# Will this change to a Trainium2 kernel pass its check?

The kernel runs 3 model parts in a row (bitnet, griffin, tinyllama) on the 8 cores of one Trainium2 chip. It is written with Tile and Bass and kept as a source tree under src/, which a build step joins into one file. The check builds it, runs it in the instruction-level simulator with the race detector on, and compares the outputs with a reference. The source before the change passes.

## The change

~~~diff
--- a/src/bitnet/ffn.py
+++ b/src/bitnet/ffn.py
@@ -61,8 +61,7 @@
     for i in range(3):
         ex.gather(gathered[i][:], jobs[i].tiles[3][:])
     mine = jobs[3].tiles[3][:REST]
-    ex.gather(gathered[3][0:REST, 1:9, :], mine)
-    ex.gather(gathered[3][REST_AT:REST_ROWS, 0:8, :], mine)
+    ex.gather_all([(gathered[3][0:REST, 1:9, :], mine), (gathered[3][REST_AT:REST_ROWS, 0:8, :], mine)])
 def down(k, chunks, weights, x1, done):
     y = []
     def finish(i):
--- a/src/bitnet/layer.py
+++ b/src/bitnet/layer.py
@@ -20,7 +20,6 @@
     prepare(k)
     table = angles.load_angles(k)
     angles.double(k, table)
-    k.last_head = load_last_head(k)
     return x, gain, table, mask
 def turned_input(k, x, gain):
     k.sums = k.tile("b_ss")
@@ -39,26 +38,23 @@
     return tables, rope.finish(tables), qkv.turn_values(k, 0, vT, rstd)
 def attention(k, hT, rstd, table, mask):
     w, last, chunks = k.stream, [k.tile(f"b_{n}4T") for n in "kv"], [k.tile(f"b_mix{i}") for i in range(3)]
-    with exchange(k, last) as ex:
+    last_head, share = load_last_head(k), slice(0, 2 * qkv.KV_SHARE)
+    with exchange(k, [*last, *chunks], 4) as ex:
         tables, keys, values = pair_keys_values(k, hT, rstd, table)
-        rope0 = qkv.query(k, 0, hT, w["b_wq"])
-        share = qkv.project_all(k, "kv", hT, k.last_head, slice(0, 2 * qkv.KV_SHARE))
-        query0 = rope0.finish(tables, k.nc.vector)
+        half_tables, k.mask, half = angles.half_tables(k, tables), attend.half_mask(k, mask), k.tile("b_hT_half")
+        embed.take_half(k, half[:], hT)
+        query0 = qkv.query(k, 0, hT, w["b_wq"]).finish(tables, k.nc.vector)
+        rope1 = qkv.query(k, 1, hT, w["b_wq"])
+        rows0 = attend.Rows(k, 0, attend.scores(k, 0, query0, keys))
+        share = qkv.project_all(k, "kv", hT, last_head, share)
+        query1 = rope1.finish(tables)
         qkv.send_last_head(k, ex, share, last)
-    banks0 = attend.scores(k, 0, query0, keys)
-    half_tables, k.mask, half = angles.half_tables(k, tables), attend.half_mask(k, mask), k.tile("b_hT_half")
-    embed.take_half(k, half[:], hT)
-    rows0 = attend.Rows(k, 0, banks0).normalized()
-    with exchange(k, chunks) as ex:
-        rope1 = qkv.query(k, 1, hT, w["b_wq"])
-        query1 = rope1.finish(tables)
-        turned0 = attend.turn(k, 0, rows0)
+        turned0 = attend.turn(k, 0, rows0.normalized())
         rope2 = qkv.query(k, 2, half, w["b_wq"])
-        last_rope = qkv.Rope(k, 1, "b_kT1", last[0], in_psum=False)
         ex.gather(chunks[0][:], attend.mix(k, 0, turned0, values)[:])
         rows1 = attend.Rows(k, 1, attend.scores(k, 1, query1, keys))
         query2 = rope2.finish(half_tables)
-        last_keys = last_rope.finish(tables)
+        last_keys = qkv.Rope(k, 1, "b_kT1", last[0], in_psum=False).finish(tables)
         rows1 = rows1.normalized()
         banks2 = attend.scores(k, 2, query2, last_keys)
         turned1 = attend.turn(k, 1, rows1)
@@ -75,7 +71,7 @@
     hidden = [k.tile(f"b_hid{i}") for i in range(4)]
     ffn.clear_rests(k, hidden)
     keep_warm(k, 2.5)
-    with exchange(k, hidden, 5) as ex:
+    with exchange(k, hidden) as ex:
         rstd = Rstd(k, "b_n2", handover.rows, D, power=1)
         ffn.up(k, ex, hidden, handover.chunks, rstd, w["b_wg"], w["b_wu"], rest)
     w.window(IN_DOWN, hidden[1][:, 0, :])
--- a/src/bitnet/qkv.py
+++ b/src/bitnet/qkv.py
@@ -11,8 +11,7 @@
 def send_last_head(k, ex, ps, gathered):
     mine = k.tile("b_kv4_mine")
     evacuate(k, mine[:], ps, engine="act")
-    for i, out in enumerate(gathered):
-        ex.gather(out[:], mine[i * KV_SHARE : (i + 1) * KV_SHARE, :], GATHER_ROWS)
+    ex.gather_all([(out[:], mine[i * KV_SHARE : (i + 1) * KV_SHARE, :]) for i, out in enumerate(gathered)], GATHER_ROWS)
 def turn_values(k, i, vT, rstd):
     out, ps = k.tile(f"b_v{i}"), k.arena.half("vt")
     for t, (t0, n) in enumerate(TOKENS):
--- a/src/common/exchange.py
+++ b/src/common/exchange.py
@@ -12,11 +12,14 @@
     def _next(self):
         self.used += 1
         return self.cc.sems[self.used - 1]
-    def gather(self, dst, src, pattern=GATHER, **sizes):
-        sem = self._next()
-        inc = self.cc.remote_dma_broadcast_einops(dst, src, remote_sem=sem, repeat=pattern, sizes=sizes or None)
-        self.k.tc.add_to_no_dep_group(SENDS, self.cc.last_trigger.ins)
-        self.cc.wait_inc(sem, inc, acquire=[dst])
+    def gather(self, dst, src, pattern=GATHER):
+        self.gather_all([(dst, src)], pattern)
+    def gather_all(self, pairs, pattern=GATHER):
+        sem, inc = self._next(), 0
+        for dst, src in pairs:
+            inc += self.cc.remote_dma_broadcast_einops(dst, src, remote_sem=sem, repeat=pattern)
+            self.k.tc.add_to_no_dep_group(SENDS, self.cc.last_trigger.ins)
+        self.cc.wait_inc(sem, inc, acquire=[dst for dst, _ in pairs])
     def to_first(self, whole, pairs):
         sem, pool = self._next(), [mybir.EngineType.Pool]
         for arm in self.k.tc.SwitchCoreId(pool):
--- a/src/common/stream.py
+++ b/src/common/stream.py
@@ -37,7 +37,9 @@
             weight.step = weight.tiles[0].shape[1]
     def window(self, n, after=None, sent=None):
         if sent is not None:
-            self.k.nc.sync.dma_start(out=self.k.arena.made[sent][0:1, 0:8], in_=self.k.zeros[0:1, 0:8])
+            tile = self.k.arena.made[sent]
+            at = (slice(0, 1), *[0] * (len(tile.shape) - 2), slice(0, 8))
+            self.k.nc.sync.dma_start(out=tile[at], in_=self.k.zeros[0:1, 0:8])
         if after is not None:
             tile = self.k.tile(f"landed{n}")
             reads_gathered(self.k, self.k.nc.sync.dma_start(out=tile[:], in_=after[0:1, 0:8]))
--- a/src/griffin/layer.py
+++ b/src/griffin/layer.py
@@ -5,7 +5,7 @@
 from src.common.warm import keep_warm
 from src.griffin import branches, ffn, gates
 from src.griffin.config import D
-from src.windows import IN_GATES, IN_OUT, IN_PROJECT, IN_UP2
+from src.windows import IN_DOWN2, IN_GATES, IN_OUT, IN_PROJECT, IN_UP2
 def run(k, y0, handover, rates, conv, last_output, send_next):
     w, x = k.stream, [y0[i][:, 0:256] for i in range(2)]
     gathered = [k.tile(f"g_u{i}") for i in range(2)]
@@ -15,13 +15,12 @@
     with exchange(k, gathered) as ex:
         rstd = Rstd(k, "g_n1", handover.rows, D)
         own_u, side = branches.branches(k, ex, gathered, handover.chunks, rstd, w["g_wu"], w["g_wy"], conv)
-    with exchange(k, last_output.rest, stream="outputs") as ex:
-        last_output.send(ex)
     w.window(IN_GATES, gathered[0][:, 0, :])
     gates.load_table(k, 0, AF.Exp)
-    last_output.turn(0)
     z = [k.tile(f"g_z{i}") for i in range(2)]
-    with exchange(k, z) as ex:
+    with exchange(k, [*z, *last_output.rest]) as ex:
+        last_output.send(ex)
+        last_output.turn(0)
         gates.recurrence(k, ex, z, gathered, w["g_wr"], w["g_wi"], own_u, side, rates)
     w.window(IN_OUT, z[0][:, 0, :])
     last_output.turn(1)
@@ -35,11 +34,12 @@
     with exchange(k, hidden) as ex:
         started = ffn.start_up(k, handover.chunks, Rstd(k, "g_n2", handover.rows, D), w["g_wg"], w["g_wup"])
         ffn.finish_up(k, ex, hidden, handover.chunks, started, w["g_wup"])
-    w.window(IN_PROJECT, hidden[2][:, 0, :])
+    w.window(IN_DOWN2, hidden[1][:, 0, :])
     gathered = k.tile("t_x")
     keep_warm(k, 3.0)
     with exchange(k, [gathered]) as ex:
         y = ffn.down(k, hidden, w["g_wd"], x1)
         send_next(ex, gathered, y)
+    w.window(IN_PROJECT, sent="t_x_mine")
     return y, gathered
 
--- a/src/tinyllama/attend.py
+++ b/src/tinyllama/attend.py
@@ -68,11 +68,10 @@
             dst = out[g * HEAD : (g + 1) * HEAD, :, parity::2]
             evacuate(k, dst, src.rearrange("p a h -> p h a"))
     return out
-def attend(k, ex, gathered, roped, v, blocks, kT, weights, meanwhile):
+def attend(k, ex, gathered, roped, v, blocks, kT, weights):
     v_row = k.tile("t_v_row")
     k.stream.issue(v_row, [(v_row[:].rearrange("o b e -> o (b e)"), v[:])], [v])
     place_queries(k, roped, blocks, kT)
-    meanwhile()
     past = arrange(k, weights["t_vp_raw"], "t_vp")
     banks = [scores(k, t, blocks, kT) for t in range(2)]
     rows = [softmax(k, t, banks[t]) for t in range(2)]
--- a/src/tinyllama/layer.py
+++ b/src/tinyllama/layer.py
@@ -9,7 +9,8 @@
         arranged = lambda: cache.arrange(k, w["t_kp_raw"], "t_kp")
         roped, v, past = qkv.queries_key_value(k, x, w, tables, arranged)
         kT = cache.turn_keys(k, past)
-        attend.attend(k, ex, mixed, roped, v, blocks, kT, w, lambda: send_out(ex))
+        attend.attend(k, ex, mixed, roped, v, blocks, kT, w)
+        send_out(ex)
         store_outs()
         keep_warm(k, 3.5)
         wo.output_projection(k, ex, mixed, w["t_wo"], residual, every)
--- a/src/windows.py
+++ b/src/windows.py
@@ -1,4 +1,4 @@
-START, AFTER_MIX, IN_UP, IN_DOWN, IN_BRANCHES, IN_GATES, IN_OUT, IN_UP2, IN_PROJECT = range(9)
+START, AFTER_MIX, IN_UP, IN_DOWN, IN_BRANCHES, IN_GATES, IN_OUT, IN_UP2, IN_DOWN2, IN_PROJECT = range(10)
 WINDOWS = [
     ["b_wk", "b_wv", "b_wq", "b_wo", "b_wg"],
     ["b_wu:3"],
@@ -8,7 +8,8 @@
     ["g_wi:1", "g_wo", "g_wg:3"],
     ["g_wg:1", "g_wup:1"],
     ["g_wup:3", "g_wd"],
-    ["t_wk", "t_wv", "t_wq", "t_kp_raw", "t_vp_raw", "t_wo"],
+    ["t_wk", "t_wv", "t_wq:1"],
+    ["t_wq:1", "t_kp_raw", "t_vp_raw", "t_wo"],
 ]
-LANDED = range(IN_UP, len(WINDOWS))
+LANDED = range(IN_UP, IN_PROJECT)
 
~~~

## Review

The diff merges several exchanges, adds gather_all with one semaphore for two broadcasts, and changes the exchange count arguments 4 and 5. How does src/common/exchange.py allot semaphores, and what does the exchange context do with its tile list and count?

~~~text
$ cat -n src/common/exchange.py | sed -n '1,70p'
1	from contextlib import contextmanager
2	from concourse.replica_groups import get_cc_xor_peer_info
3	from concourse import mybir
4	from src.common.base import GROUP, RANKS
5	GATHER = "R p c -> S p R c"
6	GATHER_TOKENS = "R p t c -> S p t R c"
7	GATHER_ROWS = "R p c -> S (R p) c"
8	SENDS = "sends"
9	class Exchange:
10	    def __init__(self, k, cc):
11	        self.k, self.cc, self.used = k, cc, 0
12	    def _next(self):
13	        self.used += 1
14	        return self.cc.sems[self.used - 1]
15	    def gather(self, dst, src, pattern=GATHER, **sizes):
16	        sem = self._next()
17	        inc = self.cc.remote_dma_broadcast_einops(dst, src, remote_sem=sem, repeat=pattern, sizes=sizes or None)
18	        self.k.tc.add_to_no_dep_group(SENDS, self.cc.last_trigger.ins)
19	        self.cc.wait_inc(sem, inc, acquire=[dst])
20	    def to_first(self, whole, pairs):
21	        sem, pool = self._next(), [mybir.EngineType.Pool]
22	        for arm in self.k.tc.SwitchCoreId(pool):
23	            rank = arm.logical % RANKS
24	            if rank:
25	                to = get_cc_xor_peer_info(arm.logical, rank, node_id_4=arm.node_id_4)
26	                for slot, source in pairs:
27	                    self.cc.remote_dma(
28	                        slot(rank),
29	                        source,
30	                        remote_sem=sem,
31	                        pid=to.peer_pid,
32	                        routing_id=to.peer_routing_id,
33	                        dma_engine_mask=to.peer_dma_mask,
34	                    )
35	            else:
36	                self.cc.wait_entry_barrier(synchronizes=[whole])
37	                peers = (get_cc_xor_peer_info(arm.logical + r, r, node_id_4=arm.node_id_4) for r in range(1, RANKS))
38	                engines = sum(bin(peer.peer_dma_mask).count("1") for peer in peers)
39	                self.cc.wait_inc(sem, engines * len(pairs), acquire=[whole])
40	def reads_gathered(k, inst):
41	    k.tc.declare_no_dep(inst.ins, group=SENDS, reason="the arrivals cover the data")
42	    return inst
43	@contextmanager
44	def exchange(k, outs, gathers=None, stream=None):
45	    if stream is None:
46	        k.exchanges += 1
47	        stream = "ab"[k.exchanges % 2]
48	    with k.tc.collective(replica_groups=GROUP, shared_outs=[o[:] for o in outs], sems=gathers or len(outs), stream=stream) as cc:
49	        yield Exchange(k, cc)
~~~

Lines 12 to 19 take one semaphore per gather; lines 45 to 48 alternate streams a and b and size the pool by gathers or len(outs). The diff merges two exchanges in bitnet/layer.py and moves load_last_head. What follows on each side of the merged exchange?

~~~text
$ cat -n src/bitnet/layer.py | sed -n '1,80p'
1	from src.bitnet import angles, attend, embed, ffn, qkv, wo
2	from src.bitnet.config import D, SCALE
3	from src.bitnet.weights import load_last_head
4	from src.common.base import OP
5	from src.common.consts import Consts
6	from src.common.exchange import exchange
7	from src.common.handover import HandOver
8	from src.common.kernel import Rank
9	from src.common.norms import Rstd
10	from src.common.warm import keep_warm, prepare
11	from src.windows import AFTER_MIX, IN_BRANCHES, IN_DOWN, IN_UP, START
12	def load(k, after_input):
13	    x, gain = embed.load_input(k)
14	    after_input()
15	    k.rank = Rank(k.nc.sync)
16	    k.stream.window(START)
17	    k.rank_dve = Rank(k.nc.vector)
18	    k.consts = Consts(k)
19	    mask = attend.make_mask(k)
20	    prepare(k)
21	    table = angles.load_angles(k)
22	    angles.double(k, table)
23	    k.last_head = load_last_head(k)
24	    return x, gain, table, mask
25	def turned_input(k, x, gain):
26	    k.sums = k.tile("b_ss")
27	    embed.squares(k, x, 0, "act")
28	    embed.squares(k, x, 1, "dve")
29	    hT = embed.turn_input(k, x, gain)
30	    embed.squares(k, x, 2, "act")
31	    return hT, embed.norm(k)
32	def pair_keys_values(k, hT, rstd, table):
33	    w, vT = k.stream, k.tile("b_vT")
34	    rope = qkv.Rope(k, 0, "b_kT0", qkv.project_all(k, "kv", hT, w["b_wk"]))
35	    k.nc.scalar.copy(vT[:], qkv.project_all(k, "kv", hT, w["b_wv"]))
36	    k.scaled_sign = k.tile("b_scaled_sign")
37	    k.nc.vector.tensor_scalar(k.scaled_sign[:], k.consts.sign[:], SCALE**0.5, None, op0=OP.mult)
38	    tables = angles.turn_angles(k, table, embed.spread_norm(k, rstd))
39	    return tables, rope.finish(tables), qkv.turn_values(k, 0, vT, rstd)
40	def attention(k, hT, rstd, table, mask):
41	    w, last, chunks = k.stream, [k.tile(f"b_{n}4T") for n in "kv"], [k.tile(f"b_mix{i}") for i in range(3)]
42	    with exchange(k, last) as ex:
43	        tables, keys, values = pair_keys_values(k, hT, rstd, table)
44	        rope0 = qkv.query(k, 0, hT, w["b_wq"])
45	        share = qkv.project_all(k, "kv", hT, k.last_head, slice(0, 2 * qkv.KV_SHARE))
46	        query0 = rope0.finish(tables, k.nc.vector)
47	        qkv.send_last_head(k, ex, share, last)
48	    banks0 = attend.scores(k, 0, query0, keys)
49	    half_tables, k.mask, half = angles.half_tables(k, tables), attend.half_mask(k, mask), k.tile("b_hT_half")
50	    embed.take_half(k, half[:], hT)
51	    rows0 = attend.Rows(k, 0, banks0).normalized()
52	    with exchange(k, chunks) as ex:
53	        rope1 = qkv.query(k, 1, hT, w["b_wq"])
54	        query1 = rope1.finish(tables)
55	        turned0 = attend.turn(k, 0, rows0)
56	        rope2 = qkv.query(k, 2, half, w["b_wq"])
57	        last_rope = qkv.Rope(k, 1, "b_kT1", last[0], in_psum=False)
58	        ex.gather(chunks[0][:], attend.mix(k, 0, turned0, values)[:])
59	        rows1 = attend.Rows(k, 1, attend.scores(k, 1, query1, keys))
60	        query2 = rope2.finish(half_tables)
61	        last_keys = last_rope.finish(tables)
62	        rows1 = rows1.normalized()
63	        banks2 = attend.scores(k, 2, query2, last_keys)
64	        turned1 = attend.turn(k, 1, rows1)
65	        rows2 = attend.Rows(k, 2, banks2)
66	        ex.gather(chunks[1][:], attend.mix(k, 1, turned1, values)[:])
67	        last_values = qkv.turn_values(k, 1, last[1], rstd)
68	        turned2 = attend.turn(k, 2, rows2.normalized())
69	        ex.gather(chunks[2][:].rearrange("p a (b t) -> p (a b) t", b=2), attend.mix(k, 2, turned2, last_values)[:])
70	    return chunks
71	def feed_forward(k, x1, handover, meanwhile):
72	    w = k.stream
73	    rest = ffn.rest_weights(k, w["b_wg"], w["b_wu"])
74	    meanwhile()
75	    hidden = [k.tile(f"b_hid{i}") for i in range(4)]
76	    ffn.clear_rests(k, hidden)
77	    keep_warm(k, 2.5)
78	    with exchange(k, hidden, 5) as ex:
79	        rstd = Rstd(k, "b_n2", handover.rows, D, power=1)
80	        ffn.up(k, ex, hidden, handover.chunks, rstd, w["b_wg"], w["b_wu"], rest)
~~~

Lines 44 to 58 hold three queries, the last-head share and scores; the diff interleaves them anew, but those lines do not show placement or what load_last_head writes. Hazards: PSUM bank reuse, SBUF tile overlap, exchange stream parity, gather count. Where are b_hT_half, b_kv4_mine, b_mix and related names placed, and where are banks taken?

~~~text
$ grep -rnE 'b_hT_half|b_kv4|b_mix|b_[kv]4T|b_last|load_last_head|arena\.|b_hT"|b_scores|b_kT1|t_x_mine' src
src/griffin/gates.py:37:    outputs = [Output(k.arena.bank("ri")[:, 0:T], w, c) for w in (wr, wi) for c in OWN_COLUMNS]
src/griffin/result.py:7:        ps = k.arena.half("y")
src/griffin/ffn.py:11:    outputs = [Output(k.arena.bank("go")[:, 0:T], weights, OWN_COLUMNS[i]) for i in range(2)]
src/griffin/ffn.py:26:    banks = [k.arena.bank("gu") for _ in range(6)]
src/griffin/ffn.py:52:    outputs = [Output(k.arena.bank("gd")[:, 0:T], weights, OWN_COLUMNS[i]) for i in range(2)]
src/griffin/branches.py:34:    outputs = [Output(k.arena.bank("uy")[:, 0:T], w, OWN_COLUMNS[i]) for w in (wu, wy) for i in range(2)]
src/common/warm.py:9:    ps = k.arena.bank("warm")
src/common/stream.py:40:            self.k.nc.sync.dma_start(out=self.k.arena.made[sent][0:1, 0:8], in_=self.k.zeros[0:1, 0:8])
src/common/vectors.py:28:        bank = k.arena.half("vec")
src/common/norms.py:10:    ps = k.arena.bank("spread") if ps is None else ps
src/common/norms.py:19:    ps = k.arena.bank("sq")
src/common/norms.py:24:        ps, n = k.arena.bank("sq"), view.shape[1]
src/common/norms.py:34:        self.bank = k.arena.bank("tot")
src/common/kernel.py:26:        return self.arena.tile(name)
src/tinyllama/angles.py:11:    ps = k.arena.bank("tangle")
src/tinyllama/plan.py:18:    ("t_x_mine", [P, 4, SEQUENCES], BF, 10, 11),
src/tinyllama/cache.py:17:        ps = k.arena.half("kT")
src/tinyllama/attend.py:7:    ps = k.arena.half("qT")
src/tinyllama/attend.py:23:        ps = k.arena.bank("ts")
src/tinyllama/attend.py:46:        ps = k.arena.half("tp")
src/tinyllama/attend.py:55:    ps = k.arena.bank("tm")
src/tinyllama/wo.py:7:    out, ps = k.tile("t_x_tokens"), k.arena.half("tx")
src/tinyllama/wo.py:14:    ps, y, both = k.arena.bank("two"), k.tile("t_y"), k.tile("t_mix_both")
src/tinyllama/qkv.py:6:    mine = k.tile("t_x_mine")
src/tinyllama/qkv.py:17:    nc, squares, ps, out = k.nc, k.tile("t_sq"), k.arena.bank("trs"), k.tile("t_rstd")
src/tinyllama/qkv.py:25:    ps = k.arena.bank(name)[:MINE, 0 : weights.tiles[0].shape[2]]
src/bitnet/angles.py:17:        ps = k.arena.half("angle")
src/bitnet/layer.py:3:from src.bitnet.weights import load_last_head
src/bitnet/layer.py:23:    k.last_head = load_last_head(k)
src/bitnet/layer.py:41:    w, last, chunks = k.stream, [k.tile(f"b_{n}4T") for n in "kv"], [k.tile(f"b_mix{i}") for i in range(3)]
src/bitnet/layer.py:49:    half_tables, k.mask, half = angles.half_tables(k, tables), attend.half_mask(k, mask), k.tile("b_hT_half")
src/bitnet/layer.py:57:        last_rope = qkv.Rope(k, 1, "b_kT1", last[0], in_psum=False)
src/bitnet/layer.py:98:    k.stream.window(AFTER_MIX, sent="b_mix_mine2")
src/bitnet/result.py:9:    ps = k.arena.half("y")
src/bitnet/result.py:13:    ps = k.arena.half("y")
src/bitnet/result.py:20:        ps = k.arena.half("y")
src/bitnet/plan.py:27:    ("b_hT", [P, TILES, T], BF, 0, 2),
src/bitnet/plan.py:28:    ("b_hT_half", [P, TILES, HALF], BF, 1, 2),
src/bitnet/plan.py:38:    ("b_kv4_mine", [2 * KV_SHARE, T], BF, 1, 3),
src/bitnet/plan.py:49:    *[(f"b_mix_mine{i}", [P, WIDTH[i]], BF, 2, 3) for i in THREE],
(59 lines in all)
~~~

The grep points to src/bitnet/plan.py, where b_hT spans phases 0 to 2, b_hT_half 1 to 2 and b_kv4_mine 1 to 3; the 40 shown lines did not place b_mix0. Given each entry's two numbers, which bitnet tiles that the diff reorders share a phase?

~~~text
$ cat -n src/bitnet/plan.py | sed -n '1,80p'
1	from src.bitnet.config import HALF, KV_SHARE, OWN, OWN_HIDDEN, REST_ROWS, T, TILES
2	from src.common.base import BF, F32, P
3	from src.common.norms import rstd_plan
4	from src.common.stream import weight_plan
5	THREE = range(3)
6	WIDTH = (T, T, HALF)
7	ROWS = [
8	    *[(f"b_wg_{i}", [P, 4, OWN_HIDDEN], BF, 0, 4) for i in range(5)],
9	    *[(f"b_wu_{i}", [P, 4, OWN_HIDDEN], BF, 0, 4) for i in range(5)],
10	    *[(f"b_wr_{i}", [P, 4, REST_ROWS], BF, 3, 4) for i in range(5)],
11	    *[(f"b_wd_{i}", [P, 8, OWN], BF, 1, 5) for i in THREE],
12	    ("b_wd_3", [P, 4, OWN], BF, 1, 5),
13	]
14	PLAN = [
15	    *[(f"b_x{t}", [P, 2560], BF, 0, 0) for t in THREE],
16	    *[(f"b_junk{t}", [P, 2560], BF, 0, 0) for t in THREE],
17	    ("b_gain_bf", [P, TILES], BF, 0, 0),
18	    ("b_gain", [P, TILES], F32, 0, 0),
19	    ("b_xown", [P, 3, 256], BF, 0, 2),
20	    ("b_xshared", [P, 2, P], BF, 0, 2),
21	    ("b_ss", [P, 3], F32, 0, 0),
22	    ("b_rstd", [P, 3], F32, 0, 2),
23	    ("b_rspread", [P, T], F32, 0, 1),
24	    ("b_rdiag", [P, T], F32, 0, 1),
25	    ("b_angles", [P, 2, 3, P], BF, 0, 1),
26	    ("b_scaled_sign", [P, 1], F32, 0, 1),
27	    ("b_hT", [P, TILES, T], BF, 0, 2),
28	    ("b_hT_half", [P, TILES, HALF], BF, 1, 2),
29	    *[(f"b_{n}_all", [P, T], F32, 1, 2) for n in ("cos", "sin")],
30	    *[(f"b_{n}_half", [P, HALF], F32, 1, 2) for n in ("cos", "sin")],
31	    *[(f"b_w{n}_0", [P, TILES, P], BF, 0, 1) for n in "kv"],
32	    ("b_w4", [P, TILES, 2 * KV_SHARE], BF, 0, 2),
33	    *weight_plan("b_wq", TILES, OWN, 4, 0, 2),
34	    *weight_plan("b_wo", TILES, OWN, 4, 0, 3),
35	    *ROWS,
36	    *[(f"b_xT{i}", [P, WIDTH[i]], BF, 2, 3) for i in THREE],
37	    ("b_vT", [P, T], BF, 1, 1),
38	    ("b_kv4_mine", [2 * KV_SHARE, T], BF, 1, 3),
39	    *[(f"b_{n}4T", [P, T], BF, 1, 2) for n in "kv"],
40	    *[(f"b_v{i}", [P, 3, P], BF, 1, 2) for i in range(2)],
41	    ("b_mask", [P, 608], BF, 0, 2),
42	    ("b_mask_half", [P, 2, T], BF, 0, 2),
43	    *[(f"b_kT{i}", [P, T], BF, 1, 2) for i in range(2)],
44	    *[(f"b_qT{i}", [P, WIDTH[i]], BF, 1, 2) for i in THREE],
45	    *[(f"b_rope_{n}{i}", [P, T], F32, 1, 1 if i == 0 else 2) for n in ("sw", "a", "b") for i in range(5)],
46	    *[(f"b_p{i}_{t}", [P, T], BF, 2, 2) for i in THREE for t in THREE],
47	    *[(f"b_pT{i}", [P, 3, WIDTH[i]], BF, 2, 2) for i in THREE],
48	    *[(f"b_stat{i}", [P, 3, 3], F32, 2, 2) for i in THREE],
49	    *[(f"b_mix_mine{i}", [P, WIDTH[i]], BF, 2, 3) for i in THREE],
50	    *[(f"b_mix{i}", [P, 8, T], BF, 2, 3) for i in range(2)],
51	    ("b_mix2", [P, 4, T], BF, 2, 3),
52	    *[(f"b_mixh{i}", [P, 8, HALF], BF, 3, 3) for i in range(2)],
53	    ("b_mixh2", [P, 4, HALF], BF, 3, 3),
54	    *[(f"b_x1_{i}", [P, WIDTH[i]], F32, 3, 5) for i in THREE],
55	    *[(f"b_x1_mine{i}", [P, WIDTH[i]], BF, 3, 4) for i in THREE],
56	    *[(f"b_sq{i}", [P, WIDTH[i]], BF, 3, 3) for i in THREE],
57	    *[(f"b_x1g{i}", [P, 8, T], BF, 3, 4) for i in range(2)],
58	    ("b_x1g2", [P, 4, T], BF, 3, 4),
59	    ("b_row", [1, T], F32, 3, 4),
60	    ("b_rows", [8, T], F32, 3, 4),
61	    *rstd_plan("b_n2", T, 4, 4),
62	    *[(f"b_h_{n}{i}", [P, T], F32, 4, 4) for n in "abc" for i in range(4)],
63	    ("b_h_d3", [P, T], F32, 4, 4),
64	    *[(f"b_hid_mine{i}", [P, T], BF, 4, 5) for i in range(4)],
65	    *[(f"b_hid{i}", [P, 8, T], BF, 4, 5) for i in THREE],
66	    ("b_hid3", [P, 9, T], BF, 4, 5),
67	    *[(f"b_hidh{i}", [P, 8, HALF], BF, 5, 5) for i in THREE],
68	    ("b_hidh3", [P, 4, HALF], BF, 5, 5),
69	    *[(f"b_y{i}", [P, WIDTH[i]], BF, 5, 8) for i in THREE],
70	    ("b_y_tail", [64, 256], BF, 5, 8),
71	    ("b_y_half", [P, 2, P], BF, 5, 8),
72	    ("b_y_main", [P, 2, 2048], BF, 5, 13),
73	    ("b_y_tails", [64, 8, 256], BF, 5, 13),
74	    ("b_y_shared", [P, 8, 2, P], BF, 5, 13),
75	]
~~~

Lines 50 and 51 give b_mix0 to b_mix2 phases 2 to 3, so their bytes may coincide with entries that end in phase 1, among them b_rspread, b_rdiag, b_angles, b_scaled_sign, b_wk_0, b_wv_0, b_vT, b_rope_*0. The merged exchange opens before pair_keys_values. From the grep's arena calls: how does src/common/arena.py place entries, create tiles and take banks?

~~~text
$ cat -n src/common/arena.py | sed -n '1,75p'
1	from src.common.base import BF, F32, P, size_of
2	LIMIT = 207 * 1024
3	BANK_BYTES = 2048
4	class Entry:
5	    def __init__(self, name, shape, dtype, born, dies):
6	        self.name, self.shape, self.dtype, self.born, self.dies = name, list(shape), dtype, born, dies
7	        size = size_of(dtype)
8	        for n in shape[1:]:
9	            size *= n
10	        self.size = -(-size // 32) * 32
11	        self.offset = None
12	def place(entries: list[Entry], limit: int = LIMIT) -> int:
13	    top, done = 0, []
14	    for e in sorted(entries, key=lambda e: (-e.size, e.born, e.name)):
15	        spot = 0
16	        for other in sorted((o for o in done if o.born <= e.dies and e.born <= o.dies), key=lambda o: o.offset):
17	            if other.offset - spot >= e.size:
18	                break
19	            spot = max(spot, other.offset + other.size)
20	        e.offset = spot
21	        done.append(e)
22	        top = max(top, spot + e.size)
23	    assert top <= limit, f"SBUF plan needs {top} bytes a partition, {limit} are there"
24	    return top
25	class Arena:
26	    def __init__(self, sbuf, psum, entries: list[tuple], banks: dict[str, tuple]):
27	        self.sbuf, self.psum, self.banks, self.uses, self.made = sbuf, psum, banks, {}, {}
28	        self.entries = {e[0]: Entry(*e) for e in entries}
29	        assert len(self.entries) == len(entries), "two entries of one name"
30	        self.top = place(list(self.entries.values()))
31	    def tile(self, name: str):
32	        e = self.entries.pop(name)
33	        self.made[name] = tile = self.sbuf.tile(e.shape, e.dtype, name=name, tag=name, offset=e.offset)
34	        return tile
35	    def bank(self, name: str, dtype=F32):
36	        n = self.uses[name] = self.uses.get(name, -1) + 1
37	        bank = self.banks[name][n % len(self.banks[name])]
38	        shape = [P, BANK_BYTES // size_of(dtype)]
39	        return self.psum.tile(shape, dtype, name=f"{name}_{n}", tag=f"{name}_{bank}", offset=bank * BANK_BYTES)
40	    def half(self, name: str):
41	        return self.bank(name, BF)
42	def usage(entries) -> list[int]:
43	    return [sum(e.size for e in entries if e.born <= s <= e.dies) for s in range(14)]
~~~

Lines 12 to 24 place entries by falling size at the first offset free over their phases; lines 35 to 39 hand out banks round robin. Whether b_mix coincides with a phase-1 entry therefore needs sizes. What values have T, HALF, TILES, OWN, KV_SHARE and the bank lists of the arena?

~~~text
$ grep -rnE '^(T|HALF|TILES|OWN|OWN_HIDDEN|KV_SHARE|REST|REST_ROWS|REST_AT|D|P|BF|RANKS|GROUP|SPLIT|CORES|N_[A-Z]+|Q_[A-Z]+|HEAD|MINE|TOKENS|OWN_COLUMNS)(, [A-Z_]+)* = |: \([0-9]|: \[[0-9]|def weight_plan|no_dep|: range\(|return \[\(f' src
src/griffin/config.py:2:T = 256
src/griffin/config.py:3:D = 2048
src/griffin/config.py:4:OWN = 256
src/griffin/config.py:5:OWN_HIDDEN = 512
src/griffin/config.py:6:TOKENS = token_tiles(T)
src/griffin/config.py:7:OWN_COLUMNS = [slice(i, OWN, 2) for i in range(2)]
src/banks.py:2:    "turn": (0, 1, 2, 3, 4, 5, 6),
src/banks.py:3:    "kv": (7, 0, 1),
src/banks.py:4:    "vt": (2, 3),
src/banks.py:5:    "spread": (4,),
src/banks.py:6:    "angle": (5, 6),
src/banks.py:7:    "q": (3, 0, 7),
src/banks.py:8:    "s": (4, 5, 6, 4, 5, 6, 0, 1),
src/banks.py:9:    "pT": (2, 3, 4),
src/banks.py:10:    "mix": (1, 7, 5),
src/banks.py:11:    "own": (4, 5),
src/banks.py:12:    "vec": (5,),
src/banks.py:13:    "wo": (7, 0, 6),
src/banks.py:14:    "down": (3, 4, 5),
src/banks.py:15:    "sq": (1, 2),
src/banks.py:16:    "tot": (1,),
src/banks.py:17:    "rest": (2,),
src/banks.py:18:    "gu": (3, 4, 5, 6, 7, 0),
src/banks.py:19:    "y": (2, 3, 4),
src/banks.py:20:    "uy": (5, 6, 7, 0),
src/banks.py:21:    "ri": (1, 2, 3, 4),
src/banks.py:22:    "go": (5, 6),
src/banks.py:23:    "gd": (7, 0),
src/banks.py:24:    "kT": (2, 3, 4),
src/banks.py:25:    "tx": (5,),
src/banks.py:26:    "tq": (6,),
src/banks.py:27:    "tk": (7,),
src/banks.py:28:    "tv": (0,),
src/banks.py:29:    "trs": (1,),
src/banks.py:30:    "qT": (5,),
src/banks.py:31:    "ts": (2, 3, 4, 6),
src/banks.py:32:    "tp": (7, 0),
src/banks.py:33:    "tm": (1,),
src/banks.py:34:    "two": (5,),
src/banks.py:35:    "tangle": (2,),
(66 lines in all)
~~~

Bank lists came, with q on 3, 0, 7 and s on 4, 5, 6 twice and then 0, 1, but bitnet's sizes did not. One open hazard is b_mix bytes on phase-1 entries inside the merged exchange. Which values do bitnet's constants have, and which other plan entries live in phases 0 to 3?

~~~text
$ grep -rnE '^(T|D|HALF|TILES|OWN|OWN_HIDDEN|KV_SHARE|REST_ROWS|HIDDEN|REST|HEADS|GATES|CONV|N|PAST) = [^\[{]*$|^(T|HALF|TILES|OWN|KV_SHARE|REST)[A-Z_, ]* = |return .*for i in range\(.*step|\b[0-3], ([0-9]|1[0-3])\),?$|\b[0-3], ([0-9]|1[0-3])\) for|def weight_plan|_plan\(.*[0-3], [0-9]+\)' src
src/griffin/config.py:2:T = 256
src/griffin/config.py:3:D = 2048
src/griffin/config.py:4:OWN = 256
src/griffin/config.py:5:OWN_HIDDEN = 512
src/griffin/config.py:6:TOKENS = token_tiles(T)
src/griffin/config.py:7:OWN_COLUMNS = [slice(i, OWN, 2) for i in range(2)]
src/griffin/plan.py:5:TWO, FOUR = range(2), range(4)
src/griffin/plan.py:7:    *weight_plan("g_wu", 16, OWN, 2, 2, 6),
src/griffin/plan.py:8:    *weight_plan("g_wy", 16, OWN, 2, 2, 6),
src/griffin/plan.py:9:    *weight_plan("g_wr", 16, OWN, 2, 3, 7),
src/griffin/plan.py:10:    *weight_plan("g_wi", 16, OWN, 2, 3, 7),
src/griffin/plan.py:11:    *weight_plan("g_wo", 16, OWN, 2, 3, 8),
src/griffin/plan.py:15:    ("g_rate", [P, 2], F32, 3, 7),
src/griffin/plan.py:16:    ("g_half_b", [P, 4], F32, 3, 7),
src/griffin/plan.py:25:    ("g_bias", [P, 2], F32, 3, 6),
src/griffin/plan.py:26:    *[(f"g_wide{i}", [P, T + 3], F32, 3, 6) for i in TWO],
src/banks.py:3:    "kv": (7, 0, 1),
src/banks.py:4:    "vt": (2, 3),
src/banks.py:7:    "q": (3, 0, 7),
src/banks.py:8:    "s": (4, 5, 6, 4, 5, 6, 0, 1),
src/banks.py:9:    "pT": (2, 3, 4),
src/banks.py:13:    "wo": (7, 0, 6),
src/banks.py:15:    "sq": (1, 2),
src/banks.py:19:    "y": (2, 3, 4),
src/banks.py:21:    "ri": (1, 2, 3, 4),
src/banks.py:24:    "kT": (2, 3, 4),
src/banks.py:36:    "warm": (3, 0, 0, 0, 2, 3),
src/common/stream.py:4:def weight_plan(name, tiles, columns, parts, born, dies):
src/common/consts.py:9:    ("causal", [P, P], BF, 0, 2),
src/common/vectors.py:5:        ("vector_rows", [P, 2 * P], BF, 0, 3),
src/common/vectors.py:6:        ("vector_cut", [1, 3 * P], BF, 0, 3),
src/tinyllama/config.py:6:PAST = 640
src/tinyllama/config.py:7:TILES = 5
src/tinyllama/config.py:9:D = 2048
src/tinyllama/config.py:10:OWN = 256
src/tinyllama/plan.py:8:    *weight_plan("t_wo", 16, OWN, 1, 10, 13),
src/tinyllama/plan.py:14:    ("t_angle_row", [1, 2, 64], BF, 0, 4),
src/bitnet/config.py:2:T = 320
src/bitnet/config.py:3:HALF = 160
src/bitnet/config.py:4:D = 2560
(100 lines in all)
~~~

The grep gave T 320, HALF 160 and D 2560, so b_mix0, b_mix1, b_wk_0, b_wv_0 and b_wd_0 to b_wd_2 are 5120 bytes if TILES is 20 and OWN 320 (likely); placement can overlap. Line 48 opens the collective with shared_outs. What does the library do with shared_outs at entry, and how does it treat overlapping tiles given by offset?

~~~text
$ grep -rnE 'shared_outs|wait_entry_barrier|def collective|overlap.*(tile|slot|offset)|offset: *(int|Optional)|release.*(overlap|last|reader)' lib/concourse
(library or docs, not printed)
~~~

That grep pointed to lib/concourse/kernels/custom_comms/integration.py line 7088 for collective, and to lib/concourse/tile_autobufs.py line 3614 for an error on overlapping live tiles. How does opening a collective tie its shared outputs to earlier and later work?

~~~text
$ cat -n lib/concourse/kernels/custom_comms/integration.py | sed -n '7088,7167p'
(library or docs, not printed)
~~~

Does a tile with a fixed offset placed over another one wait for the older tile's last read or get rejected?

~~~text
$ cat -n lib/concourse/tile_autobufs.py | sed -n '3566,3628p'
(library or docs, not printed)
~~~

The collective at line 7088 proved another function and did not show shared_outs handling; lines 3592 to 3619 of tile_autobufs.py assert that auto_bufs's own packing puts no tile on bytes still live, and say nothing of tiles placed by offset. The earlier grep listed collective_wait_slots at line 695 of lib/concourse/tile_rust.pyi: does opening wait for the shared outputs' slots?

~~~text
$ cat -n lib/concourse/tile_rust.pyi | sed -n '684,745p'
(library or docs, not printed)
~~~

Line 695 concerns semaphore handles, not the tile slots, so how opening waits is still open; so are TILES, OWN and KV_SHARE, which no printed line gave. The merged exchange makes b_mix shared from its opening. What do the docs say of shared outputs at entry, tiles with a fixed offset and a cycle of tile slots?

~~~text
$ grep -rnE 'shared_outs|[Ee]ntry barrier|entry_barrier|offset=|tile.*offset|slot.*(cycle|deadlock|wait)|(cycle|deadlock).*(slot|tile)|overlapping (tiles|bytes)' docs
(library or docs, not printed)
~~~

The docs grep pointed to docs/trainium-docs/programming-models/02-tile.md lines 48 and 87: before a tile placed with offset= is first written, Tile waits out the last use of the tiles that were written there before; and, for a pool on the bytes of released pools, the signal that permits other cores to write into a tile has to name that tile, by release= (remote_sem_update also by synchronizes=) or by shared_outs of tc.collective. Slot cycles were not shown. Does placement of b_mix0 on the bytes of a phase-1 tile stop the merged exchange?

## Verdict

1. The change opens b_mix0 to b_mix2 as shared outputs before pair_keys_values. Before, that exchange opened at bitnet/layer.py line 52, after its reads of b_wk and b_wv and its write of b_vT (line 35).
2. plan.py lines 50 and 51 still give b_mix phases 2 to 3, so arena.py line 16 lets it share bytes with entries ending in phase 1.
3. With T 320, and TILES 20 and OWN 320 (likely, not read): b_hT has 20*320*2 = 12800 bytes, b_hT_half 6400, and b_mix0, b_mix1, b_wk_0 and b_wv_0 5120 each. Their offsets are not worked out, since the plans of the other model parts were not read.
4. b_vT (640, phase 1) likely lies inside the bytes of b_mix0.
5. The opening uses b_mix0 before b_vT is first written. By the Tile page, b_vT likely waits for b_mix0's release, whose last uses depend on values from b_vT: a likely cycle.
6. Gather counts fit: one plus three mixes for 4. The bank lists show no clash on the order read. Open: stream parity, the Griffin merge, load_last_head's queue, and how the library treats shared_outs.

Forecast: deadlock.

## The check

~~~text
tile_stack_bitnet_griffin_tinyllama.py: 50 modules, 1826 lines
E   concourse.bass_interp.DeadlockException: Deadlock detected!
E   Tile b_rope_sw0_411 (needed by I-414, InstTensorCopy from src/common/rope.py:4) is waiting for a slot of tag 'b_rope_sw0' (without tag= or offset=, a tile's tag is its name) of pool 'sbuf' (bufs=1); live tiles on the bytes of that tag's free slots: b_mix0_378.
E   If tiles on the same bytes must be live at the same time, give one of them other bytes, for example with offset= or a larger ring window.
Core 0 deadlocked waiting for tile slot b_rope_sw0_411 (space=SB, bytes=163840, tag=Some("b_rope_sw0_sbuf_95")) in I-414
(cores stuck: [0]; every core's waits and its program are in check.log)
1 failed
~~~

## Finding the cause

Tile stops at the build, b_rope_sw0 waiting for bytes held by b_mix0, not b_vT as reasoned. Line 45 of plan.py ends only b_rope_*0 in phase 1. From the wait list, which other instructions wait, and from which lines?

~~~text
$ grep -rnE 'waiting|waits|live tiles|b_mix|b_rope|b_vT|b_wk_0|b_wv_0|Error|src/bitnet' check.log
2:Core 0, ins I-415, InstTensorCopy from src/common/rope.py:5 deadlocked waiting for instruction I-414, InstTensorCopy from src/common/rope.py:4 to start in instruction I-415
3:Core 0, ins I-437, InstTensorCopy from src/bitnet/layer.py:34 deadlocked waiting for instruction I-415, InstTensorCopy from src/common/rope.py:5 to start in instruction I-437
4:Core 0, ins I-449, InstTensorCopy from src/common/norms.py:15 deadlocked waiting for instruction I-437, InstTensorCopy from src/bitnet/layer.py:34 to start in instruction I-449
5:Core 0, ins I-455, InstTensorScalarPtr from src/bitnet/angles.py:22 deadlocked waiting for instruction I-449, InstTensorCopy from src/common/norms.py:15 to complete in instruction I-455
6:Core 0, ins I-461, InstTensorScalarPtr from src/bitnet/angles.py:22 deadlocked waiting for instruction I-449, InstTensorCopy from src/common/norms.py:15 to complete in instruction I-461
7:Core 0, ins I-461, InstTensorScalarPtr from src/bitnet/angles.py:22 deadlocked waiting for instruction I-455, InstTensorScalarPtr from src/bitnet/angles.py:22 to start in instruction I-461
8:Core 0, ins I-463, InstTensorTensor from src/common/rope.py:10 deadlocked waiting for instruction I-414, InstTensorCopy from src/common/rope.py:4 to complete in instruction I-463
9:Core 0, ins I-463, InstTensorTensor from src/common/rope.py:10 deadlocked waiting for instruction I-455, InstTensorScalarPtr from src/bitnet/angles.py:22 to complete in instruction I-463
10:Core 0, ins I-463, InstTensorTensor from src/common/rope.py:10 deadlocked waiting for instruction I-415, InstTensorCopy from src/common/rope.py:5 to complete in instruction I-463
11:Core 0, ins I-463, InstTensorTensor from src/common/rope.py:10 deadlocked waiting for instruction I-461, InstTensorScalarPtr from src/bitnet/angles.py:22 to start in instruction I-463
12:Core 0, ins I-464, InstTensorTensor from src/common/rope.py:11 deadlocked waiting for instruction I-414, InstTensorCopy from src/common/rope.py:4 to complete in instruction I-464
13:Core 0, ins I-464, InstTensorTensor from src/common/rope.py:11 deadlocked waiting for instruction I-415, InstTensorCopy from src/common/rope.py:5 to complete in instruction I-464
14:Core 0, ins I-464, InstTensorTensor from src/common/rope.py:11 deadlocked waiting for instruction I-461, InstTensorScalarPtr from src/bitnet/angles.py:22 to complete in instruction I-464
15:Core 0, ins I-465, InstTensorTensor from src/common/rope.py:12 deadlocked waiting for instruction I-463, InstTensorTensor from src/common/rope.py:10 to complete in instruction I-465
16:Core 0, ins I-465, InstTensorTensor from src/common/rope.py:12 deadlocked waiting for instruction I-464, InstTensorTensor from src/common/rope.py:11 to complete in instruction I-465
17:Core 0, ins I-468, InstMatmult from src/common/transpose.py:4 deadlocked waiting for instruction I-437, InstTensorCopy from src/bitnet/layer.py:34 to complete in instruction I-468
[cut]
~~~

check.log lines 2 to 17, as printed, answer: the listed instructions from I-415 to I-468 wait, directly or in turn, behind rope.py line 4 (I-414), b_vT's copy at bitnet/layer.py:34 (I-437) among them. Before b_mix is moved to phase 1, the other tiles whose use the diff moved need checking: which rope numbers and tiles do query, Rope and send_last_head in src/bitnet/qkv.py use?

~~~text
$ cat -n src/bitnet/qkv.py | sed -n '1,60p'
1	from src.bitnet.config import KV_SHARE, T, TILES, TOKENS
2	from src.common.base import P
3	from src.common.exchange import GATHER_ROWS
4	from src.common.linear import project
5	from src.common.rope import rotate, swap
6	from src.common.transpose import evacuate, transpose
7	def project_all(k, use, hT, weights, columns=slice(0, P)):
8	    ps = k.arena.bank(use)[: columns.stop - columns.start, 0 : hT.shape[2]]
9	    project(k, ps, weights, columns, [(j, hT[:, j, :]) for j in range(TILES)])
10	    return ps
11	def send_last_head(k, ex, ps, gathered):
12	    mine = k.tile("b_kv4_mine")
13	    evacuate(k, mine[:], ps, engine="act")
14	    ex.gather_all([(out[:], mine[i * KV_SHARE : (i + 1) * KV_SHARE, :]) for i, out in enumerate(gathered)], GATHER_ROWS)
15	def turn_values(k, i, vT, rstd):
16	    out, ps = k.tile(f"b_v{i}"), k.arena.half("vt")
17	    for t, (t0, n) in enumerate(TOKENS):
18	        transpose(k, ps[:n, t * P : (t + 1) * P], vT[:, t0 : t0 + n])
19	    for t, (t0, n) in enumerate(TOKENS):
20	        evacuate(k, out[:n, t, :], ps[:n, t * P : (t + 1) * P], rstd[:n, t : t + 1], engine=("dve", "act", "dve")[t])
21	    return out
22	def scratch(k, i, width=T):
23	    return [k.tile(f"b_rope_{n}{i}")[:, 0:width] for n in ("sw", "a", "b")]
24	class Rope:
25	    def __init__(self, k, n, name, heads, in_psum=True):
26	        self.k, self.name, self.heads, self.scratch = k, name, heads, scratch(k, n, heads.shape[1])
27	        swap(k, self.scratch[0], heads, in_psum)
28	    def finish(self, tables, engine=None):
29	        out = self.k.tile(self.name)
30	        rotate(self.k, out[:], self.heads, tables, self.scratch, engine or self.k.nc.gpsimd)
31	        return out
32	def query(k, i, hT, weights):
33	    return Rope(k, 2 + i, f"b_qT{i}", project_all(k, "q", hT, weights, slice(i * P, (i + 1) * P)))
~~~

The capacity for b_mix from phase 1 rests on sizes no printed line has given. Which values do TILES, OWN, OWN_HIDDEN, KV_SHARE and REST_ROWS have in src/bitnet/config.py?

~~~text
$ grep -rnE = src/bitnet/config.py
2:T = 320
3:HALF = 160
4:D = 2560
5:TILES = 20
6:KV_HEADS = 5
7:KV_SHARE = 16
8:SCALE = 0.088388348
9:TOKENS = token_tiles(T)
10:HALF_TOKENS = token_tiles(HALF)
11:OWN = 384
12:OWN_HIDDEN = 432
13:REST = 48
14:REST_AT = 64
15:REST_ROWS = REST_AT + REST
16:TWO, SHARED = 256, 2048
17:def model_chunks(chunks, tokens=slice(None)):
18:    first = [[(2 * r + i, chunks[i][:, r, tokens]) for r in range(8)] for i in (0, 1)]
21:    full = [[(8 * i + r, chunks[i][:, r, :]) for r in range(8)] for i in (0, 1, 2)]
~~~

qkv.py lines 22 to 33, with Rope(k, 0, ...) in bitnet/layer.py, show that the key rope takes b_rope_*0, which plan.py line 45 keeps in phase 1 only, and that queries take numbers 2 to 4; config.py gives TILES 20 and OWN 384. b_mix's first use now falls in phase 1 against its plan entry. Does the kernel build and run when b_mix0 to b_mix2 are planned from phase 1?

Tile reports b_rope_sw0 waiting for bytes on which b_mix0 is live. The merged `with exchange(k, [*last, *chunks], 4)` in bitnet/layer.py names b_mix0 to b_mix2 as shared outputs before pair_keys_values runs, so they are in use from phase 1. plan.py lines 50 and 51 still start them in phase 2, and place() in arena.py lines 14 to 24 therefore puts b_mix0 on the bytes of b_rope_sw0, whose entry on line 45 covers phase 1 only. rope.py line 4 (I-414) cannot write b_rope_sw0 until b_mix0 is released, while the key rope leads to the scores and mixes that precede that release. In the old source the second exchange opened after the key rope, so the order held.

~~~diff
--- a/src/bitnet/plan.py
+++ b/src/bitnet/plan.py
@@ -47,8 +47,8 @@
     *[(f"b_pT{i}", [P, 3, WIDTH[i]], BF, 2, 2) for i in THREE],
     *[(f"b_stat{i}", [P, 3, 3], F32, 2, 2) for i in THREE],
     *[(f"b_mix_mine{i}", [P, WIDTH[i]], BF, 2, 3) for i in THREE],
-    *[(f"b_mix{i}", [P, 8, T], BF, 2, 3) for i in range(2)],
-    ("b_mix2", [P, 4, T], BF, 2, 3),
+    *[(f"b_mix{i}", [P, 8, T], BF, 1, 3) for i in range(2)],
+    ("b_mix2", [P, 4, T], BF, 1, 3),
     *[(f"b_mixh{i}", [P, 8, HALF], BF, 3, 3) for i in range(2)],
     ("b_mixh2", [P, 4, HALF], BF, 3, 3),
     *[(f"b_x1_{i}", [P, WIDTH[i]], F32, 3, 5) for i in THREE],
~~~

The three b_mix tiles get bytes of their own from phase 1, the wait of b_rope_sw0 on b_mix0 should vanish, and the kernel likely builds, runs and matches the reference. The weightiest remaining risk is that placement exceeds the 207 KiB limit in phase 1 or later.

~~~text
tile_stack_bitnet_griffin_tinyllama.py: 50 modules, 1826 lines
Relative error of output 0 in the simulator: 5.014e-03
Relative error of output 1 in the simulator: 6.484e-03
Relative error of output 2 in the simulator: 6.537e-03
1 passed
~~~

## Why

In src/bitnet/layer.py the merged exchange names b_mix0 to b_mix2 as shared outputs before pair_keys_values runs. src/bitnet/plan.py started them in phase 2 and ended b_rope_sw0 in phase 1, so place() in src/common/arena.py could give both the same bytes. Tile's scheduler stopped the build: b_rope_sw0, needed by I-414 from src/common/rope.py:4, waited for bytes on which b_mix0 was live, while the gather into b_mix0 needs the keys which this rope yields. With the three b_mix entries starting in phase 1, the check passed; the runs do not isolate whether b_mix1 and b_mix2 needed it.

The plan that started b_mix0 in phase 2 held while the exchange naming b_mix0 opened after the key rope and failed when it opened before, and the early opening held once b_mix0 to b_mix2 were planned from phase 1.

Read before the verdict: src/common/exchange.py:1-70, src/bitnet/layer.py:1-80, src/bitnet/plan.py:1-80, src/common/arena.py:1-75, lib/concourse/kernels/custom_comms/integration.py:7088-7167, lib/concourse/tile_autobufs.py:3566-3628, lib/concourse/tile_rust.pyi:684-745.
